# Will this change to a Trainium2 kernel pass its check?

The kernel runs 3 model parts in a row (pe, gru, lumina) on the 8 cores of one Trainium2 chip. It is written with Tile and Bass and kept as a source tree under src/, which a build step joins into one file. The check builds it, runs it in the instruction-level simulator with the race detector on, and compares the outputs with a reference. The source before the change passes.

## The change

~~~diff
--- a/src/common/norm.py
+++ b/src/common/norm.py
@@ -35,8 +35,8 @@
         k.dve.after(k.pe, total)
         k.dve.after(k.dve, x_mark)
         mean = self.row(k.sb.bank(self.banks[0])[:, 0 : self.n])
-        centred = k.dve.mark(nc.vector.scalar_tensor_tensor(out=self.c, in0=mean, scalar=-1.0 / self.width, in1=self.x, op0=ALU.mult, op1=ALU.add))
-        self.line.after(k.dve, centred)
+        self.centred = k.dve.mark(nc.vector.scalar_tensor_tensor(out=self.c, in0=mean, scalar=-1.0 / self.width, in1=self.x, op0=ALU.mult, op1=ALU.add))
+        self.line.after(k.dve, self.centred)
         inst = nc.vector.tensor_mul(self.sq, self.c, self.c) if self.line is k.dve else nc.scalar.activation(out=self.sq, in_=self.c, func=ACT.Square)
         self.squared = self.line.mark(inst)
         k.pool.after(self.line, self.squared)
--- a/src/gru/layer.py
+++ b/src/gru/layer.py
@@ -6,7 +6,7 @@
     up, (first, second) = k.up_done, load.input_weights(k)
     groups = (([first], k.wo_done, 1), ([second], up[0], 1), (load.recurrent_weights(k), up[3], 1), (between, up[7], 12), (load.output_weights(k), up[7], 1))
     for items, mark, chunks in groups:
-        k.stream.each(items, 3, chunks, [(k.pe, mark), (k.dve, k.x2_moved)])
+        k.stream.each(items, 4, chunks, [(k.pe, mark), (k.pool, k.x2_moved), (k.dve, k.x2_read)])
 def small_loads(k, free):
     batch = Batch(k.tc, "gru_small")
     for line, mark in free:
--- a/src/main.py
+++ b/src/main.py
@@ -16,7 +16,7 @@
         self.pool, self.sp = Line(tc, nc.gpsimd, "pool"), Line(tc, nc.sync, "sp")
         self.stream, self.x = Stream(tc, self.sp), Exchange(tc, nc)
         self.up_done, self.wo_done, self.down_done, self.cols, self.mod, self.norms, self.send_free = {}, 0, 0, 0, 0, None, ()
-        self.gains = self.x2_moved = 0
+        self.gains = self.x2_moved = self.x2_read = 0
         self.sb = Arena(tc.nc, [*consts.ROWS, *vectors.ROWS, *pe_plan.ROWS, *gru_plan.ROWS, *lumina_plan.ROWS])
         consts.name_matrices(self.sb)
 def input_shard_spec():
--- a/src/pe/layer.py
+++ b/src/pe/layer.py
@@ -40,7 +40,7 @@
         k.pool.after(k.dve, projected.turns[2, 0].raw)
         k.sp.after(k.pool, k.pool.mark(nc.gpsimd.memset(sb.pe_xo[:, 1], 0.0)))
         load.own_rows(k, loads.own)
-        k.stream.each(down[:6], 3, 2)
+        k.stream.each(down, 3, 2)
     projected.late[2] = load_behind_projections
     def after_maxes():
         own.append(output.Own(k, loads.own, s.wide.read[s.wide.count - 1]))
@@ -57,11 +57,10 @@
     attention.run(k, projected, s, after_maxes, read)
     (own, first_tokens), read = own, read[0]
     k.x.off(k.sp, "mix2")
-    k.stream.each(down[6:], 2, 2)
     k.stream.each(down_last, 2, 8, [(k.pe, k.mod)])
-    h2, parts = output.run(k, s, own.mark, first_tokens, lambda i, ready: mlp.first_part(k, i, ready))
+    h2, parts = output.run(k, s, own.mark, first_tokens, lambda i, ready: mlp.first_part(k, i, ready), lambda mark, cols: mlp.move_residual(k, mark, cols))
     mod.send(k, read, [h2])
-    act, x2_mark = mlp.up(k, h2, parts)
+    act = mlp.up(k, h2, parts)
     tables.use(k, tables.GATES)
     for line in (k.act, k.dve):
         k.x.departed(line, k.x.so_far())
@@ -71,6 +70,6 @@
     k.gains = mod.gains(k)
     entry = gru_layer.Entry(k, gru_layer.small_loads(k, [(k.pe, k.up_done[0])]))
     angles = lumina_layer.Angles(k)
-    y = mlp.down(k, act, x2_mark, entry.chunk)
+    y = mlp.down(k, act, entry.chunk)
     return y, entry, angles
 
--- a/src/pe/mlp.py
+++ b/src/pe/mlp.py
@@ -43,10 +43,11 @@
             take_early()
         if j % 4 == 3:
             k.up_done[j // 4] = k.pe.n
-    bias = sb.v_bdls[:, :].unsqueeze(2).broadcast_to([P, KC, OWN])
-    k.dve.after(*ready)
-    k.x2_moved = k.dve.mark(nc.vector.tensor_tensor(out=sb.pe_x2[:, :, :], in0=sb.pe_x2e[:, :, :], in1=bias, op=ALU.add))
-    return act, k.x2_moved
+    return act
+def move_residual(k, mark, cols):
+    k.pool.after(k.dve, mark)
+    bias = k.sb.v_bdls[:, :].unsqueeze(2).broadcast_to([P, KC, cols.stop - cols.start])
+    k.x2_moved = k.pool.mark(k.nc.gpsimd.tensor_add(k.sb.pe_x2[:, :, cols], k.sb.pe_x2e[:, :, cols], bias))
 def output_chunk(k, y, m, ps, mark):
     k.dve.after(k.pe, mark)
     y[m] = k.dve.mark(
@@ -54,10 +55,10 @@
             out=k.sb.pe_y0[:, m], in0=ps, scalar=vectors.col(k, "pe_ls_m", m), in1=k.sb.pe_x2[:, m], op0=ALU.mult, op1=ALU.add
         )
     )
-def down(k, act, x2_mark, follow):
+def down(k, act, follow):
     nc, sb = k.nc, k.sb
     y = {}
-    k.dve.after(k.dve, x2_mark)
+    k.dve.after(k.pool, k.x2_moved)
     for m in range(NOW):
         ps = sb.bank(BANKS_DOWN[m % 4])[:, 0:OWN]
         k.pe.after(k.act, act[HC // 2])
--- a/src/pe/output.py
+++ b/src/pe/output.py
@@ -61,22 +61,25 @@
         self.norm.root()
     def finish(self):
         return self.k.dve, self.norm.finish(self.h2, vectors.col(self.k, "pe_b_m", 0, KC))
-def run(k, s, x_mark, first, part):
+def run(k, s, x_mark, first, part, move):
     second, third, parts = Tokens(k, 1, k.act), Tokens(k, 2, k.act), []
     scores = s.score_ring.read[s.score_ring.count - 1]
     ready = first.finish()
     second.products(free=[(k.dve, first.mark)])
     second.residual(x_mark)
     parts.append(part(0, (ready, scores)))
+    move(second.mark, slice(0, second.cols.stop))
     second.sums()
     third.products(free=[scores])
     k.wo_done = third.projected
     third.residual(x_mark)
+    move(third.mark, third.cols)
     parts.append(part(1, ()))
     second.root()
     for pair in s.kept[LAST]:
         k.pe.after(*pair)
     third.sums()
+    k.x2_read = third.norm.centred
     second.finish()
     parts.append(part(2, ()))
     third.root()
~~~

## Review

The change moves the residual copy pe_x2 to the pool engine, adds a field x2_read, raises the second argument of the gru call of k.stream.each from 3 to 4, and joins down[6:] to the earlier call for down[:6]. How does src/pe/layer.py order the loads, the pool work and the exchanges around the changed lines?

~~~text
$ cat -n src/pe/layer.py | sed -n '1,80p'
1	from src.common import consts, tables, vectors
2	from src.common.lines import Batch
3	from src.gru import layer as gru_layer
4	from src.lumina import layer as lumina_layer
5	from src.lumina import load as lumina_load
6	from src.lumina import mod
7	from src.pe import attention, first, load, mlp, output
8	from src.pe.config import TILES
9	class Loads:
10	    def __init__(self, k):
11	        tc = k.tc
12	        self.early, self.late, self.consts, self.qkv = (Batch(tc, n) for n in ("early", "late", "consts", "qkv"))
13	        self.angles, self.own = Batch(tc, "angles"), Batch(tc, "own")
14	        self.x = [Batch(tc, f"x{t}") for t in range(TILES)]
15	def start(k):
16	    loads = Loads(k)
17	    load.x_and_weights(k, loads.x, loads.qkv)
18	    consts.load(k, loads.consts)
19	    tables.use(k, tables.GATES)
20	    vectors.load_early(k, loads.early)
21	    load.angles(k, loads.angles)
22	    k.pid = k.nc.partition_id()
23	    for key, out, in_ in lumina_load.mod_weights(k):
24	        k.stream.push(key, out, in_)
25	    vectors.load_late(k, loads.late)
26	    return loads
27	def run(k):
28	    nc, sb = k.nc, k.sb
29	    loads = start(k)
30	    loads.x[TILES - 1].done(k.sp)
31	    down, down_last = load.down_weights(k)
32	    for key, out, in_ in (*load.output_weights(k), *load.up_weights(k)):
33	        k.stream.push(key, out, in_)
34	    projected, s = first.run(k, loads)
35	    own, read = [], []
36	    def load_behind_projections():
37	        k.sp.after(k.pe, projected.last)
38	        k.sp.after(k.pe, projected.turns[2, 0].turned)
39	        k.sp.after(k.dve, projected.turns[2, 0].raw)
40	        k.pool.after(k.dve, projected.turns[2, 0].raw)
41	        k.sp.after(k.pool, k.pool.mark(nc.gpsimd.memset(sb.pe_xo[:, 1], 0.0)))
42	        load.own_rows(k, loads.own)
43	        k.stream.each(down[:6], 3, 2)
44	    projected.late[2] = load_behind_projections
45	    def after_maxes():
46	        own.append(output.Own(k, loads.own, s.wide.read[s.wide.count - 1]))
47	        t, free = output.Tokens(k, 0, k.dve), [s.narrow.read[s.narrow.count - 1]]
48	        own.append(t)
49	        products = [lambda m=m: t.products(range(m, m + 2), free) for m in range(0, 8, 2)]
50	        none = lambda: None
51	        return [*own[0].calls(), *products, lambda: t.residual(own[0].mark), none, none, t.sums, none, none, t.root]
52	    def columns(*blocks):
53	        k.mod = mod.columns(k, projected.silu, blocks)
54	    for i in range(5):
55	        projected.beside[i] = lambda i=i: columns(*range(2 * i, min(2 * i + 2, 9)))
56	    projected.beside[5] = lambda: read.append(mod.keep(k, k.mod))
57	    attention.run(k, projected, s, after_maxes, read)
58	    (own, first_tokens), read = own, read[0]
59	    k.x.off(k.sp, "mix2")
60	    k.stream.each(down[6:], 2, 2)
61	    k.stream.each(down_last, 2, 8, [(k.pe, k.mod)])
62	    h2, parts = output.run(k, s, own.mark, first_tokens, lambda i, ready: mlp.first_part(k, i, ready))
63	    mod.send(k, read, [h2])
64	    act, x2_mark = mlp.up(k, h2, parts)
65	    tables.use(k, tables.GATES)
66	    for line in (k.act, k.dve):
67	        k.x.departed(line, k.x.so_far())
68	        k.x.off(line, "mix2")
69	    gru_layer.prefetch(k, lumina_load.projection_weights(k))
70	    lumina_layer.prefetch_early(k)
71	    k.gains = mod.gains(k)
72	    entry = gru_layer.Entry(k, gru_layer.small_loads(k, [(k.pe, k.up_done[0])]))
73	    angles = lumina_layer.Angles(k)
74	    y = mlp.down(k, act, x2_mark, entry.chunk)
75	    return y, entry, angles
~~~

src/pe/layer.py lines 36-43 issue down[:6] behind the projections, while down[6:] waited until line 60 after attention. The change pushes every entry of down at line 43. Which tiles and offsets do down and down_last write, as src/pe/load.py states them?

~~~text
$ cat -n src/pe/load.py | sed -n '1,80p'
1	from concourse import bass
2	from src.pe.config import TILES
3	from src.pe.plan import DN_COLS
4	def x_and_weights(k, tiles, weights):
5	    names = iter(enumerate(("pe_w_q", "pe_w_k", "pe_w_v")))
6	    for t in range(TILES):
7	        tiles[t].load(k.nc.sync, k.sb.pe_x[:, t], k.ins["pe_x"][t * 128 : (t + 1) * 128, :])
8	        if t in (1, 2, 3):
9	            i, name = next(names)
10	            weights.load(k.nc.sync, k.sb.w_qkv[:, i], k.ins[name][:, :].rearrange("(p k) n -> p k n", k=8))
11	def angles(k, batch):
12	    for i, name in enumerate(("pe_cos", "pe_sin")):
13	        batch.load(k.nc.sync, k.sb.pe_angn[:, i], k.ins[name][:, :].rearrange("(t p) d -> p t d", p=128))
14	def own_rows(k, batch):
15	    nc, sb = k.nc, k.sb
16	    x = k.ins["pe_x"][:, :].rearrange("(i c b) d -> c i b d", c=8, b=16)
17	    mine = x[bass.ds(k.pid, 1)]
18	    batch.load(nc.sync, sb.pe_xo[:, 0], mine[0:1, 0:8].squeeze(0))
19	    batch.load(nc.sync, sb.pe_xo[0:32, 1], mine[0:1, 8:10].squeeze(0))
20	def output_weights(k):
21	    src = k.ins["pe_w_o"][:, :].rearrange("(k p) n -> p k n", p=128)
22	    return [(f"w_o{i}", k.sb.w_o[:, 4 * i : 4 * i + 4], src[:, 4 * i : 4 * i + 4]) for i in range(2)]
23	def up_weights(k):
24	    src = k.ins["pe_w_up"][:, :].rearrange("(k p) (g n) -> p g k n", p=128, n=512)
25	    return [(f"w_up{g}", k.sb.w_up[:, g], src[:, g]) for g in range(8)]
26	def down_weights(k):
27	    src, sb = k.ins["pe_w_down"][:, :].rearrange("(j p) n -> p j n", p=128), k.sb
28	    groups = [slice(4 * g, 4 * g + 4) for g in range(8)]
29	    out = [(f"w_dn{g}", sb.w_dn[:, j], src[:, j, 0:DN_COLS]) for g, j in enumerate(groups)]
30	    return out, [("w_dn_last", sb.w_dn_last[:, :, :], src[:, :, DN_COLS:1024])]
~~~

src/pe/load.py lines 26-30 showed eight down groups, w_dn[:, 4g:4g+4] for g 0 to 7, and apart from them w_dn_last; groups 6 and 7 are the entries moved earlier. Where does src/pe/plan.py place w_dn, w_dn_last, pe_x2, pe_x2e and pe_xo, and which tensors overlap them?

~~~text
$ cat -n src/pe/plan.py | sed -n '1,80p'
1	from src.common.names import BF, F32, P
2	from src.pe.config import FIRST
3	W_QKV, W_O, W_UP, W_DN, A0 = 4096, 10240, 26624, 92160, 157696
4	X_TILES = W_DN + 45056
5	DN_COLS = 6 * P
6	ROWS = (
7	    ("w_qkv", W_QKV, (P, 3, 8, P), BF, "start", "qkv"),
8	    ("w_o", W_O, (P, 8, 1024), BF, "start", "wo"),
9	    ("w_up", W_UP, (P, 8, 8, 512), BF, "start", "up"),
10	    ("w_dn_last", W_DN, (P, 32, 2 * P), BF, "att", "l_wo"),
11	    ("w_dn", W_DN + 16384, (P, 32, DN_COLS), BF, "att", "down"),
12	    ("pe_x", X_TILES, (P, 10, 1024), BF, "start", "qkv"),
13	    ("pe_hT", A0, (P, 8, 1280), BF, "start", "qkv"),
14	    ("pe_hn", W_DN + 32768, (P, 4, 1024), BF, "start", "qkv"),
15	    ("pe_qb", A0 + 20736, (P, 2, 2, 512), BF, "start", "qkv"),
16	    ("pe_t1", A0 + 26624, (P, 2, 512), BF, "start", "qkv"),
17	    ("pe_t2", W_DN + 40960, (P, 2, 512), BF, "start", "qkv"),
18	    ("pe_cvb", A0 + 28672, (P, P), F32, "start", "qkv"),
19	    ("pe_qa", A0 + 29184, (P, 2, 1280), BF, "start", "att"),
20	    ("pe_ka", A0 + 34304, (P, 2, 1280), BF, "start", "att"),
21	    ("pe_va", A0 + 39424, (P, 10, 2, 66), BF, "start", "att"),
22	    ("pe_cosT", A0 + 44544, (P, 1280), BF, "start", "qkv"),
23	    ("pe_sinT", A0 + 47104, (P, 1280), BF, "start", "qkv"),
24	    ("pe_mixall", A0 + 49664, (P, 8, 160), BF, "start", "wo"),
25	    ("v_bqkv", A0 + 53504, (1, 3, P), BF, "start", "qkv"),
26	    ("pe_angn", A0 + 52224, (P, 2, 10, 32), BF, "start", "qkv"),
27	    ("pe_angx", W_DN + 43008, (P, 8, 2, 32, 2), BF, "start", "qkv"),
28	    ("pe_PT0", A0, (P, 10, 512), BF, "att", "att"),
29	    ("pe_PT1", A0 + 10240, (P, 10, 512), BF, "att", "att"),
30	    ("pe_m2", A0 + 20480, (P, 2, 4, 2), F32, "att", "att"),
31	    ("pe_m1", A0 + 20608, (P, 2, 4), BF, "att", "att"),
32	    ("pe_mixt", A0 + 20672, (P, 4, P), BF, "att", "att"),
33	    ("pe_rl", A0 + 21696, (P, 2, 4), F32, "att", "att"),
34	    ("pe_mix", A0 + 24768, (P, 8, 160), BF, "att", "wo"),
35	    ("pe_xo", A0 + 44544, (P, 2, 1024), BF, "att", "att"),
36	    ("pe_x2e", W_QKV, (P, 8, 160), F32, "att", "up"),
37	    ("pe_x2", A0, (P, 8, 160), F32, "up", "l_wo"),
38	    ("pe_c0", A0 + 21728, (P, 8, FIRST), F32, "att", "wo"),
39	    ("pe_x2b0", A0 + 27328, (P, 8, FIRST), BF, "att", "att"),
40	    ("pe_sq0", A0 + 42080, (P, 8, FIRST), BF, "att", "wo"),
41	    ("pe_h2a", A0 + 43104, (P, 8, FIRST), BF, "att", "wo"),
42	    ("pe_rs0", A0 + 52224, (P, 2, FIRST), F32, "att", "wo"),
43	    ("pe_x2b", A0 + 5120, (P, 8, 96), BF, "wo", "wo"),
44	    ("pe_c", A0 + 7680, (P, 8, 64), F32, "wo", "wo"),
45	    ("pe_cb", A0 + 11776, (P, 8, 32), F32, "wo", "wo"),
46	    ("pe_sq", A0 + 12800, (P, 8, 96), BF, "wo", "wo"),
47	    ("pe_h2", A0 + 15360, (P, 8, 96), BF, "wo", "up"),
48	    ("pe_rstd", A0 + 17920, (P, 2, 96), F32, "wo", "wo"),
49	    ("pe_hid", A0 + 29184, (P, 32, 160), BF, "wo", "l_wo"),
50	    ("pe_y0", A0 + 19200, (P, 8, 160), BF, "down", "l_wo"),
51	    ("pe_y0n", A0 + 21760, (P, 2, 1024), BF, "down", "l_wo"),
52	)
~~~

In src/pe/plan.py pe_x2 (line 37, A0, phase up) shares bytes with pe_PT0 (line 28), and groups 6 and 7 of w_dn end at W_DN + 65536, over pe_x. Open hazards: pe_x2 written over pe_PT0; w_dn 6-7 over pe_x; pe_x2e reread; gru loads over pe_x2e. In src/pe/output.py, which engine reads and writes pe_x2e and in which column ranges, and what is marked by residual, products and sums?

~~~text
$ cat -n src/pe/output.py | sed -n '1,80p'
1	from src.common import banks, consts, norm, tables, vectors
2	from src.common.names import ALU, P
3	from src.pe.attention import LAST
4	from src.pe.config import CHUNKS, EPS, FIRST, KC, OWN, WIDTH
5	BANKS_OWN = banks.of("own")
6	class Own:
7	    def __init__(self, k, batch, free):
8	        self.k = k
9	        batch.done(k.pe)
10	        k.pe.after(*free)
11	    def calls(self):
12	        return [lambda i=i: self.quarter(i) for i in range(4)]
13	    def quarter(self, i):
14	        k, nc, sb, half = self.k, self.k.nc, self.k.sb, i // 2
15	        ps = sb.bank_bf(BANKS_OWN[half])[:, 0 : 4 * OWN].rearrange("p (k t) -> p k t", k=4)
16	        for c in (2 * i, 2 * i + 1):
17	            nc.tensor.transpose(ps[:, c % 4, 0:P], sb.pe_xo[:, 0, c * P : (c + 1) * P], sb.k_ident[:, :])
18	            inst = nc.tensor.transpose(ps[:, c % 4, P:OWN], sb.pe_xo[:, 1, c * P : (c + 1) * P], sb.k_ident[:, 0:32])
19	        if i % 2:
20	            k.dve.after(k.pe, k.pe.mark(inst))
21	            k.dve.after(k.pool, k.cols)
22	            rows = slice(4 * half, 4 * half + 4)
23	            bias = sb.v_bols[:, rows].unsqueeze(2).broadcast_to([P, 4, OWN])
24	            self.mark = k.dve.mark(nc.vector.tensor_tensor(out=sb.pe_x2e[:, rows], in0=ps, in1=bias, op=ALU.add))
25	class Tokens:
26	    def __init__(self, k, j, line):
27	        sb, (_, _, _, _, n, at) = k.sb, CHUNKS[j]
28	        self.k, self.j, self.line, self.cols = k, j, line, slice(at, at + n)
29	        self.bank = sb.bank(banks.of(f"wo{j}"))[:, 0 : KC * n].rearrange("p (m t) -> p m t", t=n)
30	        self.x = sb.pe_x2e[:, :, self.cols]
31	        if j == 0:
32	            self.c, self.xb, sq, rs, self.h2 = sb.pe_c0[:, :, :], sb.pe_x2b0[:, :, :], sb.pe_sq0[:, :, :], sb.pe_rs0[:, :, :], sb.pe_h2a[:, :, :]
33	        else:
34	            c, late = (sb.pe_c, sb.pe_cb)[j - 1], slice(at - FIRST, at - FIRST + n)
35	            self.c, self.xb, sq, rs, self.h2 = c[:, :, :], sb.pe_x2b[:, :, late], sb.pe_sq[:, :, late], sb.pe_rstd[:, :, late], sb.pe_h2[:, :, late]
36	        self.norm = norm.Stepwise(k, line, self.x, self.xb, self.c, sq, rs, WIDTH, consts.eps(k, EPS), banks.of(f"norm{j}"))
37	    def products(self, chunks=range(KC), free=()):
38	        k, sb = self.k, self.k.sb
39	        k.x.arrived(k.pe, f"mix{self.j}")
40	        for i in range(2):
41	            k.stream.wait(k.pe, f"w_o{i}")
42	        for pair in free:
43	            k.pe.after(*pair)
44	        for m in chunks:
45	            for r in range(KC):
46	                w = sb.w_o[:, r, m * P : (m + 1) * P]
47	                inst = k.nc.tensor.matmul(self.bank[:, m], lhsT=w, rhs=sb.pe_mixall[:, r, self.cols], start=m + r == 0, stop=r == KC - 1, skip_group_check=True)
48	        if KC - 1 in chunks:
49	            self.projected = k.pe.mark(inst)
50	    def residual(self, x_mark):
51	        k, nc = self.k, self.k.nc
52	        k.dve.after(k.pe, self.projected)
53	        k.dve.after(k.dve, x_mark)
54	        k.dve.chain(nc.vector.tensor_mul(self.c, self.bank, self.norm.wide(vectors.col(k, "pe_ls_a", 0, KC))))
55	        self.mark = k.dve.mark(nc.vector.tensor_add(self.x, self.c, self.x))
56	        self.line.after(k.dve, self.mark)
57	        self.rounded = self.line, self.line.mark((nc.scalar.copy if self.line is k.act else nc.vector.tensor_copy)(self.xb, self.x))
58	    def sums(self):
59	        self.norm.sums(self.mark, self.rounded, vectors.col(self.k, "pe_g_m", 0, KC))
60	    def root(self):
61	        self.norm.root()
62	    def finish(self):
63	        return self.k.dve, self.norm.finish(self.h2, vectors.col(self.k, "pe_b_m", 0, KC))
64	def run(k, s, x_mark, first, part):
65	    second, third, parts = Tokens(k, 1, k.act), Tokens(k, 2, k.act), []
66	    scores = s.score_ring.read[s.score_ring.count - 1]
67	    ready = first.finish()
68	    second.products(free=[(k.dve, first.mark)])
69	    second.residual(x_mark)
70	    parts.append(part(0, (ready, scores)))
71	    second.sums()
72	    third.products(free=[scores])
73	    k.wo_done = third.projected
74	    third.residual(x_mark)
75	    parts.append(part(1, ()))
76	    second.root()
77	    for pair in s.kept[LAST]:
78	        k.pe.after(*pair)
79	    third.sums()
80	    second.finish()
~~~

What does the mean step read as self.x, and which engine reads pe_x2e last in a norm?

~~~text
$ cat -n src/common/norm.py | sed -n '1,80p'
1	from src.common.names import ACT, ALU, P
2	def sums(k, parts, bank, n):
3	    for i, part in enumerate(parts):
4	        mark = sum_part(k, part, bank, n, i == 0, i == len(parts) - 1)
5	    return mark
6	def sum_part(k, part, bank, n, first, last):
7	    rows, line, mark = part
8	    k.pe.after(line, mark)
9	    inst = k.nc.tensor.matmul(k.sb.bank(bank)[:, 0:n], lhsT=k.sb.k_ones[:, :], rhs=rows, start=first, stop=last)
10	    return k.pe.mark(inst) if last else 0
11	def root(k, bank, n, mark, width, eps, ln, rstd):
12	    nc = k.nc
13	    k.act.after(k.pe, mark)
14	    m = k.act.mark(nc.scalar.activation(out=ln, in_=k.sb.bank(bank)[:, 0:n], func=ACT.Ln, scale=1.0 / width, bias=eps))
15	    k.act.after(k.act, m)
16	    m = k.act.mark(nc.scalar.activation(out=rstd, in_=ln, func=ACT.Exp, scale=-0.5))
17	    return m
18	def finish(steps):
19	    while True:
20	        try:
21	            next(steps)
22	        except StopIteration as end:
23	            return end.value
24	class Stepwise:
25	    def __init__(self, k, line, x, xb, c, sq, rs, width, eps, banks):
26	        self.k, self.line, self.x, self.xb, self.c, self.sq, self.rs = k, line, x, xb, c, sq, rs
27	        self.width, self.eps, self.banks, self.chunks, self.n = width, eps, banks, x.shape[1], x.shape[2]
28	    def row(self, ap):
29	        return ap.unsqueeze(1).broadcast_to([P, self.chunks, self.n])
30	    def wide(self, column):
31	        return column.unsqueeze(2).broadcast_to([P, self.chunks, self.n])
32	    def sums(self, x_mark, ready, gain):
33	        k, nc = self.k, self.k.nc
34	        total = sums(k, [(self.xb[:, i], *ready) for i in range(self.chunks)], self.banks[0], self.n)
35	        k.dve.after(k.pe, total)
36	        k.dve.after(k.dve, x_mark)
37	        mean = self.row(k.sb.bank(self.banks[0])[:, 0 : self.n])
38	        centred = k.dve.mark(nc.vector.scalar_tensor_tensor(out=self.c, in0=mean, scalar=-1.0 / self.width, in1=self.x, op0=ALU.mult, op1=ALU.add))
39	        self.line.after(k.dve, centred)
40	        inst = nc.vector.tensor_mul(self.sq, self.c, self.c) if self.line is k.dve else nc.scalar.activation(out=self.sq, in_=self.c, func=ACT.Square)
41	        self.squared = self.line.mark(inst)
42	        k.pool.after(self.line, self.squared)
43	        self.gained = k.pool.chain(nc.gpsimd.tensor_mul(self.c, self.c, self.wide(gain)))
44	    def root(self):
45	        total = sums(self.k, [(self.sq[:, i], self.line, self.squared) for i in range(self.chunks)], self.banks[1], self.n)
46	        self.rooted = root(self.k, self.banks[1], self.n, total, self.width, self.eps, self.rs[:, 1], self.rs[:, 0])
47	    def finish(self, out, bias):
48	        k, nc = self.k, self.k.nc
49	        k.dve.after(k.pool, self.gained)
50	        k.dve.after(k.act, self.rooted)
51	        k.dve.chain(nc.vector.tensor_mul(self.c, self.c, self.row(self.rs[:, 0])))
52	        return k.dve.mark(nc.vector.tensor_add(out, self.c, self.wide(bias)))
53	def split_norm(k, x_mark, x, total, c, sq, ln, rstd, chunks, n, width, eps, banks, out, gain, parts, follow):
54	    nc = k.nc
55	    k.dve.after(k.pe, total)
56	    k.dve.after(k.dve, x_mark)
57	    mean = k.sb.bank(banks[0])[:, 0:n].unsqueeze(1).broadcast_to([P, chunks, n])
58	    centred = k.dve.chain(nc.vector.scalar_tensor_tensor(out=c, in0=mean, scalar=-1.0 / width, in1=x, op0=ALU.mult, op1=ALU.add))
59	    k.act.after(k.dve, centred)
60	    squared = k.act.mark(nc.scalar.activation(out=sq, in_=c, func=ACT.Square))
61	    for i, part in enumerate(parts):
62	        wide = gain[:, part].unsqueeze(2).broadcast_to([P, part.stop - part.start, n])
63	        follow(i, k.dve.mark(nc.vector.tensor_mul(out[:, part], c[:, part], wide)))
64	    yield
65	    return root(k, banks[1], n, sums(k, [(sq[:, i], k.act, squared) for i in range(chunks)], banks[1], n), width, eps, ln, rstd)
~~~

The moves start after dve marks of residual (output.py 55), norm.py 38 reads pe_x2e. Further hazards: marks of x2_moved used elsewhere, bias v_bdls. Where are these fields named?

~~~text
$ grep -rnE 'x2_moved|v_bdls|pe_x2\b|pe_x2e|pe_PT|PT0|wo_done|up_done|small_loads|pe_x\b|\.gains' src
src/main.py:18:        self.up_done, self.wo_done, self.down_done, self.cols, self.mod, self.norms, self.send_free = {}, 0, 0, 0, 0, None, ()
src/main.py:19:        self.gains = self.x2_moved = 0
src/pe/norm.py:10:    x = sb.pe_x[:, t]
src/pe/norm.py:28:        nc.vector.tensor_scalar(out=sb.pe_hn[:, t % 4], in0=sb.pe_x[:, t], scalar1=sb.v_mv[:, slot, 0:1], scalar2=sb.v_rs[:, slot : slot + 1], op0=ALU.subtract, op1=ALU.mult)
src/pe/output.py:24:            self.mark = k.dve.mark(nc.vector.tensor_tensor(out=sb.pe_x2e[:, rows], in0=ps, in1=bias, op=ALU.add))
src/pe/output.py:30:        self.x = sb.pe_x2e[:, :, self.cols]
src/pe/output.py:73:    k.wo_done = third.projected
src/pe/layer.py:71:    k.gains = mod.gains(k)
src/pe/layer.py:72:    entry = gru_layer.Entry(k, gru_layer.small_loads(k, [(k.pe, k.up_done[0])]))
src/pe/mlp.py:45:            k.up_done[j // 4] = k.pe.n
src/pe/mlp.py:46:    bias = sb.v_bdls[:, :].unsqueeze(2).broadcast_to([P, KC, OWN])
src/pe/mlp.py:48:    k.x2_moved = k.dve.mark(nc.vector.tensor_tensor(out=sb.pe_x2[:, :, :], in0=sb.pe_x2e[:, :, :], in1=bias, op=ALU.add))
src/pe/mlp.py:49:    return act, k.x2_moved
src/pe/mlp.py:54:            out=k.sb.pe_y0[:, m], in0=ps, scalar=vectors.col(k, "pe_ls_m", m), in1=k.sb.pe_x2[:, m], op0=ALU.mult, op1=ALU.add
src/pe/plan.py:12:    ("pe_x", X_TILES, (P, 10, 1024), BF, "start", "qkv"),
src/pe/plan.py:28:    ("pe_PT0", A0, (P, 10, 512), BF, "att", "att"),
src/pe/plan.py:29:    ("pe_PT1", A0 + 10240, (P, 10, 512), BF, "att", "att"),
src/pe/plan.py:36:    ("pe_x2e", W_QKV, (P, 8, 160), F32, "att", "up"),
src/pe/plan.py:37:    ("pe_x2", A0, (P, 8, 160), F32, "up", "l_wo"),
src/pe/attention.py:53:    probs = (sb.pe_PT0, sb.pe_PT1)[h]
src/pe/attention.py:65:    probs, out = (sb.pe_PT0, sb.pe_PT1)[h], outputs(k, job)
src/pe/load.py:7:        tiles[t].load(k.nc.sync, k.sb.pe_x[:, t], k.ins["pe_x"][t * 128 : (t + 1) * 128, :])
src/pe/load.py:16:    x = k.ins["pe_x"][:, :].rearrange("(i c b) d -> c i b d", c=8, b=16)
src/gru/layer.py:6:    up, (first, second) = k.up_done, load.input_weights(k)
src/gru/layer.py:7:    groups = (([first], k.wo_done, 1), ([second], up[0], 1), (load.recurrent_weights(k), up[3], 1), (between, up[7], 12), (load.output_weights(k), up[7], 1))
src/gru/layer.py:9:        k.stream.each(items, 3, chunks, [(k.pe, mark), (k.dve, k.x2_moved)])
src/gru/layer.py:10:def small_loads(k, free):
src/common/vectors.py:19:    ("v_bdls", 2592, (P, 8), F32, "start", "end"),
src/common/vectors.py:57:    return k.pool.chain(nc.gpsimd.tensor_mul(sb.v_bdls[:, :], col(k, "pe_b_down", 0, 8), col(k, "pe_ls_m", 0, 8)))
src/lumina/layer.py:4:        k.stream.push(key, out, in_, [(k.pe, k.up_done[7])])
src/lumina/mlp.py:9:    for pair in (*free, (k.dve, k.gains)):
src/lumina/plan.py:74:MIDDLE_USE = ("k_mats", "k_eps", "v_cols", "w_dn_last", "pe_hid", "pe_x2", "pe_y0", "pe_y0n", "g_yT", "g_y1", "l_mod", "l_g2", "l_recv", "l_x2", "l_xT", "l_x2b", "l_c", "l_sq2", "l_rstd", "l_h2", "l_h2all", "l_rsall", "l_w_gate", "l_w_up", "l_sh2", "l_bgu")
src/lumina/fold.py:14:        line.after(self.k.dve, self.k.gains)
~~~

gru/layer.py line 9 is the lone user of k.x2_moved outside mlp.py. The v_bdls product is chained on pool. In src/pe/attention.py, which engines read the pe_PT tiles?

~~~text
$ cat -n src/pe/attention.py | sed -n '1,80p'
1	from collections import defaultdict
2	from src.common import banks, softmax, tables
3	from src.common.names import AXIS, P
4	from src.pe.config import CHUNKS, SCALE, TILES
5	PIECES = ((0, 512), (512, 768))
6	BANKS_NARROW, BANKS_WIDE, BANKS_FIRST = banks.of("max")[:1], banks.of("max")[1:2], banks.of("max_first")[::2]
7	BANKS_SCORE, BANKS_OUT, BANKS_EARLY = banks.of("score"), banks.of("out"), banks.of("tile")
8	JOBS = [(j, h) for j in range(len(CHUNKS)) for h in range(2)]
9	LAST = len(CHUNKS) - 1
10	EACH = 65
11	WAIT, SPARE = 2, 11
12	EARLY = 2
13	DIVIDE, TURN = 1, 2
14	class State:
15	    def __init__(self, k):
16	        self.narrow, self.wide, self.wide_first = (softmax.Pass(slots) for slots in (BANKS_NARROW, BANKS_WIDE, BANKS_FIRST))
17	        self.score_ring, self.early_ring = softmax.Pass(BANKS_SCORE), softmax.Pass(BANKS_EARLY)
18	        self.rows, self.scored, self.weighed, self.divided, self.turned, self.kept = {}, {}, {}, {}, {}, {}
19	        self.first, self.maxes, row = [], [], None
20	        for i, job in enumerate(JOBS):
21	            first, second, finish = max_units(k, self, job, i < EARLY)
22	            self.first += first if i < EARLY else []
23	            units = second if i < EARLY else [unit for pair in zip(first, second) for unit in pair]
24	            self.maxes += [*units[:2], *([row] if row else []), *units[2:]]
25	            row = finish
26	        self.maxes += [lambda: None, row]
27	    def early(self, k, count):
28	        for _ in range(count):
29	            self.first.pop(0)()
30	def max_units(k, s, job, early):
31	    sb, nc = k.sb, k.nc
32	    j, h = job
33	    _, _, t0, n, _, _ = CHUNKS[j]
34	    tiles = n // P
35	    m, marks = sb.pe_m1[:, h, 0:tiles], []
36	    def unit(t, i):
37	        k0, width = PIECES[i]
38	        ring = ((s.early_ring if early else s.narrow), (s.wide if s.score_ring.count else s.wide_first))[i]
39	        softmax.max_unit(k, ring, sb.pe_qa[:, h, t0 + t * P : t0 + (t + 1) * P], sb.pe_ka[:, h], k0, width, sb.pe_m2[:, h, t, i : i + 1])
40	        if (t, i) == (tiles - 1, 1):
41	            k.dve.after(*ring.read[ring.count - 1])
42	            marks.append(k.dve.mark(nc.vector.reduce_max(out=m, in_=sb.pe_m2[:, h, 0:tiles], axis=AXIS.X)))
43	    def finish():
44	        copier = k.act if job == JOBS[0] else k.dve
45	        s.rows[job] = copier, softmax.max_rows(k, m, marks[0], tiles, s.narrow, sb.pe_qa[64:65, h, t0 : t0 + n], copier)
46	    return [lambda t=t: unit(t, 0) for t in range(tiles)], [lambda t=t: unit(t, 1) for t in range(tiles)], finish
47	def units_of(job):
48	    tiles = 512 // CHUNKS[job[0]][3]
49	    return [(job, t, tiles) for t in range(0, TILES, tiles)]
50	def score(k, s, job, t, tiles):
51	    sb, (j, h) = k.sb, job
52	    _, _, t0, n, _, _ = CHUNKS[j]
53	    probs = (sb.pe_PT0, sb.pe_PT1)[h]
54	    if t == 0:
55	        k.pe.after(*s.rows[job])
56	    free = (k.pe, s.weighed.get((j - 1, h, t + tiles - 1)))
57	    keys = [sb.pe_ka[:, h, u * P : (u + 1) * P] for u in range(t, t + tiles)]
58	    s.scored[job, t] = softmax.score_unit(k, s.score_ring, sb.pe_qa[:, h, t0 : t0 + n], keys, n, SCALE, probs[:, t : t + tiles, 0:n], free)
59	def outputs(k, job):
60	    tiles = CHUNKS[job[0]][3] // P
61	    return k.sb.bank(BANKS_OUT[job[1]])[:, 0 : tiles * EACH].rearrange("p (t e) -> p t e", e=EACH)
62	def value(k, s, job, t, tiles):
63	    sb, (j, h) = k.sb, job
64	    n = CHUNKS[j][3]
65	    probs, out = (sb.pe_PT0, sb.pe_PT1)[h], outputs(k, job)
66	    if t == 0:
67	        k.pe.after(k.dve, s.divided.get((j - 1, h)))
68	        for pair in s.kept.get(j - 1, ()) if h == 1 else ():
69	            k.pe.after(*pair)
70	    for u in range(t, t + tiles):
71	        inst = softmax.weigh_unit(k, out, sb.pe_va[:, u, h, 0:EACH], probs[:, u, 0:n], s.scored[job, t], u == 0, u == TILES - 1)
72	    s.weighed[j, h, t + tiles - 1] = k.pe.mark(inst)
73	def divide(k, s, job):
74	    sb, (j, h) = k.sb, job
75	    out = outputs(k, job)
76	    tiles = out.shape[1]
77	    rec = sb.pe_rl[:, h, 0:tiles]
78	    k.dve.after(k.pe, s.weighed[j, h, TILES - 1])
79	    k.dve.after(k.pe, s.turned.get(j - 1))
80	    k.dve.chain(k.nc.vector.reciprocal(rec, out[:, :, 64]))
~~~

In src/pe/attention.py, lines 50-58 pass pe_PT0 as score output, and value (lines 62-72) reads it on pe; output.py 52 puts pe's projection mark before the residual that releases each move. Which gru tensors in src/gru/plan.py are placed over W_QKV, W_O, W_DN and A0, and in what stages?

~~~text
$ cat -n src/gru/plan.py | sed -n '1,75p'
1	from src.common.names import BF, F32, P
2	from src.pe.plan import A0, W_DN
3	W0 = 4096
4	G0 = A0 + 29184 + 10240
5	ROWS = (
6	    ("g_w_in", W0, (P, 6, 2304), BF, "down", "gru"),
7	    ("g_w_back", W0 + 27648, (P, 6, 2304), BF, "down", "gru"),
8	    ("g_w_o", W0 + 55296, (P, 6, 768), BF, "down", "l_wo"),
9	    ("g_h", G0, (P, 192), F32, "down", "gru"),
10	    ("g_hs", G0 + 768, (P, 192), F32, "gru", "gru"),
11	    ("g_hb", G0 + 1536, (P, 192), BF, "down", "gru"),
12	    ("g_hT", G0 + 1920, (P, 6, 7, 32), BF, "down", "l_wo"),
13	    ("g_zh", G0 + 4608, (P, 192), F32, "gru", "gru"),
14	    ("g_nu", G0 + 5376, (P, 192), F32, "gru", "gru"),
15	    ("g_zhb", G0 + 6144, (P, 192), BF, "gru", "gru"),
16	    ("g_nub", G0 + 6528, (P, 192), BF, "gru", "gru"),
17	    ("g_b_in", G0 + 6912, (1, 2304), BF, "down", "gru"),
18	    ("g_b_o", G0 + 11520, (1, 768), BF, "down", "l_wo"),
19	    ("g_r", A0 + 25856, (P, 192), F32, "gru", "gru"),
20	    ("g_z", A0 + 26624, (P, 192), F32, "gru", "gru"),
21	    ("g_n", A0 + 27392, (P, 192), F32, "gru", "gru"),
22	    ("g_t", A0 + 28160, (P, 192), F32, "gru", "gru"),
23	    ("g_y1", W_DN + 16384, (P, 2, 768), BF, "gru", "l_wo"),
24	    ("g_yT", A0 + 17664, (P, 6, 64), BF, "gru", "l_wo"),
25	)
~~~

Within the printed plans, src/gru/plan.py puts g_w_in at 4096, over pe_x2e. How far does the first input group reach in src/gru/load.py?

~~~text
$ cat -n src/gru/load.py | sed -n '1,60p'
1	from src.gru.config import EACH, GROUPS, UNIT_ROWS
2	def input_weights(k):
3	    src = k.ins["gru_w_in"][:, :].rearrange("(k p) n -> p k n", p=128)
4	    return [(f"g_w_in{i}", k.sb.g_w_in[:, 3 * i : 3 * i + 3], src[:, 3 * i : 3 * i + 3]) for i in range(2)]
5	def by_unit(name, dst, src):
6	    return [(f"{name}{i}", dst[at : at + n, chunk], src[unit : unit + n, :]) for i, (chunk, at, unit, n) in enumerate(UNIT_ROWS)]
7	def recurrent_weights(k):
8	    return by_unit("g_w_back", k.sb.g_w_back, k.ins["gru_w_back"])
9	def output_weights(k):
10	    return by_unit("g_w_o", k.sb.g_w_o, k.ins["gru_w_o"])
11	def small(k, batch):
12	    nc, sb, ins = k.nc, k.sb, k.ins
13	    batch.load(nc.gpsimd, sb.g_b_in[:, :], ins["gru_b_in"][:].rearrange("(r n) -> r n", r=1))
14	    batch.load(nc.gpsimd, sb.g_b_o[:, :], ins["gru_b_o"][:].rearrange("(r n) -> r n", r=1))
15	    for j in range(GROUPS):
16	        for twice in range(2):
17	            at = 32 * j + 16 * twice
18	            batch.load(nc.gpsimd, sb.g_hb[at : at + 16, :], ins["gru_h0"][:, EACH * j : EACH * (j + 1)])
~~~

What are CHUNKS, FIRST and OWN in src/, and what is the order of STAGES?

~~~text
$ grep -rnE 'CHUNKS =|FIRST =|FIRST,|OWN|STAGES|^    \(\(?[0-9], |"(rest|start)", "(qkv|att|start)"' src
src/pe/config.py:5:OWN = TOKENS // CORES
src/pe/config.py:8:CHUNKS = ((0, 4, 0, 512, 64, 0), (4, 4, 512, 512, 64, 64), (8, 2, 1024, 256, 32, 128))
src/pe/config.py:9:FIRST = 64
src/pe/output.py:4:from src.pe.config import CHUNKS, EPS, FIRST, KC, OWN, WIDTH
src/pe/output.py:5:BANKS_OWN = banks.of("own")
src/pe/output.py:15:        ps = sb.bank_bf(BANKS_OWN[half])[:, 0 : 4 * OWN].rearrange("p (k t) -> p k t", k=4)
src/pe/output.py:18:            inst = nc.tensor.transpose(ps[:, c % 4, P:OWN], sb.pe_xo[:, 1, c * P : (c + 1) * P], sb.k_ident[:, 0:32])
src/pe/output.py:23:            bias = sb.v_bols[:, rows].unsqueeze(2).broadcast_to([P, 4, OWN])
src/pe/output.py:34:            c, late = (sb.pe_c, sb.pe_cb)[j - 1], slice(at - FIRST, at - FIRST + n)
src/pe/mlp.py:3:from src.pe.config import FIRST, HIDDEN, KC, OWN
src/pe/mlp.py:6:BANKS, BANKS_FIRST, BANKS_DOWN = banks.of("up"), banks.of("up0"), banks.of("down")
src/pe/mlp.py:36:        ps = sb.bank(BANKS[j % 4])[:, 0 : OWN - FIRST]
src/pe/mlp.py:41:        act[j] = k.act.mark(gelu(k, j, slice(FIRST, OWN), ps))
src/pe/mlp.py:46:    bias = sb.v_bdls[:, :].unsqueeze(2).broadcast_to([P, KC, OWN])
src/pe/mlp.py:62:        ps = sb.bank(BANKS_DOWN[m % 4])[:, 0:OWN]
src/pe/mlp.py:76:    ps, cols = k.sb.bank(bank)[:, 0:OWN], slice((m - NOW) * P, (m - NOW + 1) * P)
src/pe/mlp.py:90:            inst = k.nc.tensor.transpose(self.b[:, m * P : (m + 1) * P], sb.pe_y0[:, m, P:OWN], sb.k_ident[:, :])
src/pe/mlp.py:104:        inst = nc.tensor.transpose(b[:, at], sb.pe_y0[:, m, P:OWN], sb.k_ident[:, :])
src/pe/plan.py:7:    ("w_qkv", W_QKV, (P, 3, 8, P), BF, "start", "qkv"),
src/pe/plan.py:12:    ("pe_x", X_TILES, (P, 10, 1024), BF, "start", "qkv"),
src/pe/plan.py:13:    ("pe_hT", A0, (P, 8, 1280), BF, "start", "qkv"),
src/pe/plan.py:14:    ("pe_hn", W_DN + 32768, (P, 4, 1024), BF, "start", "qkv"),
src/pe/plan.py:15:    ("pe_qb", A0 + 20736, (P, 2, 2, 512), BF, "start", "qkv"),
src/pe/plan.py:16:    ("pe_t1", A0 + 26624, (P, 2, 512), BF, "start", "qkv"),
src/pe/plan.py:17:    ("pe_t2", W_DN + 40960, (P, 2, 512), BF, "start", "qkv"),
src/pe/plan.py:18:    ("pe_cvb", A0 + 28672, (P, P), F32, "start", "qkv"),
src/pe/plan.py:19:    ("pe_qa", A0 + 29184, (P, 2, 1280), BF, "start", "att"),
src/pe/plan.py:20:    ("pe_ka", A0 + 34304, (P, 2, 1280), BF, "start", "att"),
src/pe/plan.py:21:    ("pe_va", A0 + 39424, (P, 10, 2, 66), BF, "start", "att"),
src/pe/plan.py:22:    ("pe_cosT", A0 + 44544, (P, 1280), BF, "start", "qkv"),
src/pe/plan.py:23:    ("pe_sinT", A0 + 47104, (P, 1280), BF, "start", "qkv"),
src/pe/plan.py:25:    ("v_bqkv", A0 + 53504, (1, 3, P), BF, "start", "qkv"),
src/pe/plan.py:26:    ("pe_angn", A0 + 52224, (P, 2, 10, 32), BF, "start", "qkv"),
src/pe/plan.py:27:    ("pe_angx", W_DN + 43008, (P, 8, 2, 32, 2), BF, "start", "qkv"),
src/pe/attention.py:6:BANKS_NARROW, BANKS_WIDE, BANKS_FIRST = banks.of("max")[:1], banks.of("max")[1:2], banks.of("max_first")[::2]
src/common/stages.py:1:STAGES = ("start", "qkv", "att", "wo", "up", "down", "gru", "gru_out", "l_in", "l_qkv", "l_att", "l_wo", "l_ff", "l_down", "end")
src/common/arena.py:2:from src.common.stages import STAGES
src/common/arena.py:3:FIRST, END = 16512, 229344
src/common/arena.py:14:    stage = STAGES.index
src/common/banks.py:1:from src.common.stages import STAGES
(64 lines in all)
~~~

src/pe/config.py line 8 sets own columns 0, 64, 128 with widths 64, 64, 32, so the two moves cover 0 to 128 and 128 to 160. How does src/pe/norm.py end the reads of pe_x tiles 4 to 9?

~~~text
$ cat -n src/pe/norm.py | sed -n '1,60p'
1	from src.common import consts
2	from src.common.warm import warm
3	from src.common.names import ALU
4	from src.pe.config import CHUNKS, EPS, KC
5	class Norm:
6	    def __init__(self):
7	        self.stats, self.roots, self.rows, self.turned, self.copied = {}, {}, {}, {}, {}
8	def stats(k, s, t, x_batch):
9	    nc, sb, slot = k.nc, k.sb, t % 3
10	    x = sb.pe_x[:, t]
11	    x_batch.done(k.dve)
12	    nc.vector.bn_stats(sb.v_st[:, slot, 0], x[:, 0:512])
13	    m = k.dve.mark(nc.vector.bn_stats(sb.v_st[:, slot, 1], x[:, 512:1024]))
14	    k.dve.after(k.dve, m)
15	    s.stats[t] = k.dve.mark(nc.vector.bn_aggr(sb.v_mv[:, slot], sb.v_st[:, slot].rearrange("p a b -> p (a b)")))
16	def rows(k, s, t):
17	    nc, sb, slot = k.nc, k.sb, t % 3
18	    rs = sb.v_rs[:, slot : slot + 1]
19	    k.pool.after(k.dve, s.stats[t])
20	    k.pool.chain(nc.gpsimd.tensor_scalar_add(rs, sb.v_mv[:, slot, 1:2], EPS))
21	    s.roots[t] = k.pool.mark(consts.inverse_root(k, rs, 1))
22	def scale(k, s, t):
23	    nc, sb, slot = k.nc, k.sb, t % 3
24	    k.dve.after(k.pool, s.roots[t])
25	    k.dve.after(k.dve, s.stats[t])
26	    k.dve.after(k.pe, s.turned.get(t - 4))
27	    s.rows[t] = k.dve.mark(
28	        nc.vector.tensor_scalar(out=sb.pe_hn[:, t % 4], in0=sb.pe_x[:, t], scalar1=sb.v_mv[:, slot, 0:1], scalar2=sb.v_rs[:, slot : slot + 1], op0=ALU.subtract, op1=ALU.mult)
29	    )
30	def turn(k, s, t, banks, spare, idle):
31	    nc, sb, bank = k.nc, k.sb, banks[t % 2]
32	    ps = sb.bank_bf(bank).rearrange("p (k t) -> p k t", k=KC)
33	    warm(k, spare, idle)
34	    k.pe.after(k.dve, s.rows[t])
35	    k.pe.after(k.act, s.copied.get(t - 2))
36	    for c in range(KC):
37	        inst = nc.tensor.transpose(ps[:, c], sb.pe_hn[:, t % 4, c:1024:KC], sb.k_ident[:, :])
38	    s.turned[t] = k.pe.mark(inst)
39	    first, blocks, at, n, _, _ = CHUNKS[min(t // 4, 2)]
40	    dst = sb.pe_hT[:, :, at : at + n].rearrange("p k (c i b) -> p k i c b", c=8, i=blocks)[:, :, t - first]
41	    k.act.after(k.pe, s.turned[t])
42	    s.copied[t] = k.act.mark(nc.scalar.copy(dst, ps.rearrange("p k (c b) -> p k c b", b=16)))
~~~

In src/pe/first.py, which product is projected.last, and does every normalised tile come before it on pe?

~~~text
$ cat -n src/pe/first.py | sed -n '75,154p'
75	    f.bias()
76	    f.scale(2)
77	    f.gain()
78	    f.turn(2)
79	    f.scale(3)
80	    f.turn(3)
81	    f.more_gain()
82	    f.stats(4)
83	    f.spread(0, 0, 1, 2, 3)
84	    f.stats(5)
85	    f.scale(4)
86	    f.stats(6)
87	    warm(k, project.BANK_SPARE, 6)
88	    f.ready(0)
89	    f.product(0, 1)
90	    f.turn(4)
91	    f.product(0, 0)
92	    f.scale(5)
93	    f.turn(5)
94	    f.table(0)
95	    f.stats(7)
96	    f.spread(1, 0, 1)
97	    f.scale(6)
98	    f.turn(6)
99	    f.value_product(0, 0, 1)
100	    f.stats(8)
101	    f.spread(1, 2, 3)
102	    f.scale(7)
103	    f.turn(7)
104	    f.value_product(0, 2, 3)
105	    f.angled(0, 1)
106	    f.angled(0, 0)
107	    f.stats(9)
108	    f.scale(8)
109	    f.summed(0, 1)
110	    f.summed(0, 0, k.dve)
111	    f.table(1)
112	    f.spread(2, 0, 1, 2, 3)
113	    f.blank(6, 7, 8)
114	    f.ready(1)
115	    f.product(1, 1)
116	    f.turn(8)
117	    f.scale(9)
118	    f.turn(9)
119	    f.angled(1, 1)
120	    f.product(1, 0)
121	    s = attention.begin(k, f.p, f.n)
122	    s.early(k, 2)
123	    f.summed(1, 1)
124	    f.table(2)
125	    f.ready(2)
126	    f.product(2, 1)
127	    f.angled(1, 0)
128	    s.early(k, 2)
129	    f.values(0)
130	    f.summed(1, 0)
131	    f.product(2, 0)
132	    f.angled(2, 1)
133	    s.early(k, 1)
134	    f.vectors()
135	    f.summed(2, 1)
136	    s.early(k, 1)
137	    f.value_product(1, 0, 1)
138	    s.early(k, 2)
139	    f.value_product(1, 2, 3)
140	    f.values(1)
141	    p = f.p
142	    k.norms, p.tables = f.n, f.tables[2]
143	    def value_product():
144	        f.value_product(2, 0, 1)
145	        p.last = f.marks[2]
146	    def queries():
147	        f.angled(2, 0)
148	        k.pe.after(k.pool, k.cols)
149	        f.summed(2, 0, bank=project.BANK_SPARE)
150	    none = lambda: None
151	    p.beside = [*(none,) * 6, value_product]
152	    p.late = {0: queries, 1: lambda: f.values(2)}
153	    return p, s
~~~

norm.py lines 12-13 and 28 read pe_x on dve and line 34 puts pe's turn of each tile after that; first.py runs f.turn(9) at line 118, before line 145 sets the mark of projected.last. Does the changed kernel pass the build, the detector and the comparison?

## Verdict

1. The change moves the residual copy from one dve operation after h2 to two pool operations, loads w_dn groups 6 and 7 earlier, and releases the gru loads on pool and dve marks.
2. pe_x2 over pe_PT0: attention emits the value products on pe before output.run. output.py 52-55 marks each residual after a later pe product, and each move waits for that mark. This hazard is closed.
3. pe_x2e: the moves read columns 0-128 and 128-160 (config.py 8). The third residual may write 128-160 during the first move; likely no overlap.
4. g_w_in at 4096 over pe_x2e: k.x2_moved ends as the second move's mark, after the first on pool. x2_read is the third centring (norm.py 38), behind earlier dve reads and, through the pe sums, the act copies. g_w_in[:, 0:3] ends at 4096 + 3*4608 = 17920, inside w_o, covered by wo_done.
5. w_dn 6-7 over pe_x tiles 4-9: dve reads them before f.turn(9), which precedes projected.last; sp waits for it (layer.py 37). This hazard is closed.
6. Dropped dve wait: y0 waits for pe, and dve's wait for the last move is met by gained, a later pool mark.
7. Pool order: move, gain, move, gain; no circular wait found. Detector granularity weighs most and stays likely, not proved.

Forecast: passes.

## The check

~~~text
tile_stack_pe_gru_lumina.py: 47 modules, 2353 lines
Relative error of output 0 in the simulator: 2.944e-03
Relative error of output 1 in the simulator: 4.072e-03
Relative error of output 2 in the simulator: 4.547e-03
1 passed
~~~

## What the pass rests on

The verdict run printed 1 passed with three relative errors below 5e-03, so the changed kernel passes. The order with most weight is the pool wait on the dve residual mark at the head of move_residual in src/pe/mlp.py. What does the check report when that wait is gone?

The wait k.pool.after(k.dve, mark) in move_residual holds the pool addition until dve has added the projected tokens into pe_x2e (output.py line 55). Without it, pool has waited for the last attention copies through the scatter of mix2, which come before the residual of the second tokens. Pool can then read columns 64 to 128 of pe_x2e while dve has yet to write them. The detector should name a read on pool and a write on dve of pe_x2e that nothing orders.

~~~diff
--- a/src/pe/mlp.py
+++ b/src/pe/mlp.py
@@ -45,7 +45,6 @@
             k.up_done[j // 4] = k.pe.n
     return act
 def move_residual(k, mark, cols):
-    k.pool.after(k.dve, mark)
     bias = k.sb.v_bdls[:, :].unsqueeze(2).broadcast_to([P, KC, cols.stop - cols.start])
     k.x2_moved = k.pool.mark(k.nc.gpsimd.tensor_add(k.sb.pe_x2[:, :, cols], k.sb.pe_x2e[:, :, cols], bias))
 def output_chunk(k, y, m, ps, mark):
~~~

Data race: the race detector should stop the run with a RaceCondition on pe_x2e, between the pool addition of the first move and the dve tensor_add of the second residual.

~~~text
tile_stack_pe_gru_lumina.py: 47 modules, 2352 lines
E   concourse.bass_interp.WorkerRaceCondition: Worker process crashed during simulation: 1 (exit code 1), 2 (exit code 1), 3 (exit code 1), 4 (exit code 1), 5 (exit code 1), 6 (exit code 1), 8 (exit code 1)
E   Worker 1 raised bass_rust.RaceCondition: Single-core race (core 0)
E   WRITE(timed_kernel/pe_x2e_139) without proper synchronization with prior op READ(timed_kernel/pe_x2e_139) which is Pool instruction #63, but this WRITE is only synchronized with Pool instructions through #62.
E   Prior Instruction I-2015 :  PL TensorTensor out=[dt.float32@timed_kernel/pe_x2_140_set:[[1280, 128], [160, 8], [1, 128]]] in=[dt.float32@timed_kernel/pe_x2e_139_set:[[1280, 128], [160, 8], [1, 128]], dt.float32@timed_kernel/v_bdls_102_set:[[8, 128], [1, 8], [0, 128]]] op=AluOpType.add  update:S[line_pool]++1 layer=timed_kernel
E   Current Instruction I-1945 : DVE TensorTensor wait:S[line_dve]>=119 out=[dt.float32@timed_kernel/pe_x2e_139_set+64:[[1280, 128], [160, 8], [1, 64]]] in=[dt.float32@timed_kernel/pe_c_147_set:[[512, 128], [1, 512]], dt.float32@timed_kernel/pe_x2e_139_set+64:[[1280, 128], [160, 8], [1, 64]]] op=AluOpType.add  update:S[line_dve]++1 layer=timed_kernel
E   Prior READ AP: PhysicalAccessPattern(ap=[[1280, 128], [160, 8], [1, 128]], offset=0, dtype=dt.float32, dynamic_ap_info=None, memref='timed_kernel/pe_x2e_139', memsetref='timed_kernel/pe_x2e_139_set', shape_register=None, bass_ap=None)
E   Current WRITE AP: PhysicalAccessPattern(ap=[[1280, 128], [160, 8], [1, 64]], offset=64, dtype=dt.float32, dynamic_ap_info=None, memref='timed_kernel/pe_x2e_139', memsetref='timed_kernel/pe_x2e_139_set', shape_register=None, bass_ap=None)
E   Shadow view of prior READ:970
E   Shadow view of current WRITE:1038
E   Prior Instruction Traceback:
E     File "test_sim_stack_pe_gru_lumina.py", line 1161, in test_tile_stack_pe_gru_lumina
E       _rtest()
E     File "test_sim_stack_pe_gru_lumina.py", line 867, in test_tile_stack_pe_gru_lumina
E       _ret = tile_stack_pe_gru_lumina_kernel(tc, ins, outs)
E     File "src/main.py:35, in tile_stack_pe_gru_lumina_kernel
E       schedule__run(k)
E     File "src/schedule.py:15, in schedule__run
E       schedule__stages(k)
E     File "src/schedule.py:21, in schedule__stages
E       y, entry, angles = pe_layer__run(k)
E     File "src/pe/layer.py:61, in pe_layer__run
E       h2, parts = pe_output__run(k, s, own.mark, first_tokens, lambda i, ready: pe_mlp__first_part(k, i, ready), lambda mark, cols: pe_mlp__move_residual(k, mark, cols))
E     File "src/pe/output.py:71, in pe_output__run
E       move(second.mark, slice(0, second.cols.stop))
E     File "src/pe/layer.py:61, in <lambda>
E       h2, parts = pe_output__run(k, s, own.mark, first_tokens, lambda i, ready: pe_mlp__first_part(k, i, ready), lambda mark, cols: pe_mlp__move_residual(k, mark, cols))
E     File "src/pe/mlp.py:49, in pe_mlp__move_residual
E       k.x2_moved = k.pool.mark(k.nc.gpsimd.tensor_add(k.sb.pe_x2[:, :, cols], k.sb.pe_x2e[:, :, cols], bias))
E   Current Instruction Traceback:
E     File "test_sim_stack_pe_gru_lumina.py", line 1161, in test_tile_stack_pe_gru_lumina
E       _rtest()
E     File "test_sim_stack_pe_gru_lumina.py", line 867, in test_tile_stack_pe_gru_lumina
E       _ret = tile_stack_pe_gru_lumina_kernel(tc, ins, outs)
E     File "src/main.py:35, in tile_stack_pe_gru_lumina_kernel
E       schedule__run(k)
E     File "src/schedule.py:15, in schedule__run
E       schedule__stages(k)
E     File "src/schedule.py:21, in schedule__stages
E       y, entry, angles = pe_layer__run(k)
E     File "src/pe/layer.py:61, in pe_layer__run
...
E     File "src/pe/output.py:55, in residual
E       self.mark = k.dve.mark(nc.vector.tensor_add(self.x, self.c, self.x))
E   caused by RuntimeError: in instruction I-1945: OpDebugInfo(OpDebugInfoData { op_name: None, tensorizer_id: None, filename: Some("tile_stack_pe_gru_lumina.py"), lineno: Some(2104), bass_funcname: Some("pe_output__Tokens.residual"), kernel_name: Some("test_tile_stack_pe_gru_lumina:timed_kernel"), 
E   (The other workers' errors are in this exception's `raised`, and on stderr.)
1 failed
~~~

## Why

In src/pe/mlp.py, move_residual makes pool wait on line_dve for the residual mark before its addition reads pe_x2e and writes pe_x2. The changed kernel passed. With that wait alone removed, worker 1 raised a RaceCondition: the dve write of columns 64 to 128 of pe_x2e (output.py line 55) was not ordered with the pool read of columns 0 to 128. The patch removed the wait for both moves, and the report names the first. The runs do not isolate the earlier w_dn loads, the waits before the gru loads, or the reuse of pe_PT0's bytes by pe_x2. In both passing versions, each addition that copies pe_x2e into pe_x2 was ordered after the dve residual writes to the columns it read; the version without that wait failed.

Read before the verdict: src/pe/layer.py:1-80, src/pe/load.py:1-80, src/pe/plan.py:1-80, src/pe/output.py:1-80, src/common/norm.py:1-80, src/pe/attention.py:1-80, src/gru/plan.py:1-75, src/gru/load.py:1-60, src/pe/norm.py:1-60, src/pe/first.py:75-154.
